# Will this change to a Trainium2 kernel pass its check?

The kernel runs 4 model parts in a row (deberta, fastc, griffin, zamba) on the 8 cores of one Trainium2 chip. It is written with Tile and Bass and kept as a source tree under src/, which a build step joins into one file. The check builds it, runs it in the instruction-level simulator with the race detector on, and compares the outputs with a reference. The source before the change passes.

## The change

~~~diff
--- a/src/common/warm.py
+++ b/src/common/warm.py
@@ -7,9 +7,11 @@
     k.nc.gpsimd.memset(k.sb("zeros", [128, N], BF)[:], 0.0)
 def keep(k, bank, count):
     on(k, k.ps(bank, [128, N], F32)[:], count)
-def follow(k, bank, tiles):
+def follow(k, bank, tiles, count=2):
     for tile in tiles:
-        k.nc.tensor.matmul(k.ps(bank, [128, 256], F32)[:], lhsT=k["ident32"][: tile.shape[0]], rhs=tile, start=True, stop=True)
+        ps = k.ps(bank, [128, 256], F32)
+        for _ in range(count):
+            k.nc.tensor.matmul(ps[:], lhsT=k["ident32"][: tile.shape[0]], rhs=tile, start=True, stop=True)
 def on(k, ps, count):
     for _ in range(count):
         k.nc.tensor.matmul(ps, lhsT=k["ident"][:], rhs=k["zeros"][:], start=True, stop=True)
--- a/src/griffin/mlp.py
+++ b/src/griffin/mlp.py
@@ -21,20 +21,23 @@
         k.nc.scalar.activation(out=gl[:], in_=t[:], func=AF.Gelu_apprx_tanh)
     def unit(self, m):
         self.k.nc.vector.tensor_tensor(out=self.hid[:, m, :], in0=self.ps[m, 1][:], in1=self.gl[m][:], op=ALU.mult)
-    def gated(self, first=lambda: None, second=lambda: None, third=lambda: None):
+    def gated(self, *between):
+        between = list(between)
+        def other():
+            if between:
+                between.pop(0)()
+        self.product(0, 0)
         self.product(0, 1)
+        other()
+        self.norm()
         self.gate(0)
-        self.product(1, 0)
-        first()
-        self.unit(0)
-        self.product(1, 1)
-        self.gate(1)
-        self.product(2, 0)
-        self.unit(1)
-        second()
-        self.product(2, 1)
-        third()
-        self.gate(2)
+        for m in (1, 2):
+            self.product(m, 0)
+            other()
+            self.unit(m - 1)
+            self.product(m, 1)
+            other()
+            self.gate(m)
         self.unit(2)
     def down(self):
         k, w, hid, part = self.k, self.k.stream.get("g_down"), self.hid, self.k.sb("g_part", [128, KD, HALF])
@@ -44,7 +47,7 @@
 def finish(k, half):
     here = slice(half * HALF, (half + 1) * HALF)
     y2T = k["y2T"] if half else k.sb("y2T", [128, TOKENS])
-    ps, y = k.ps(3 + half, [128, HALF], F32), k.sb("g_y", [128, HALF], F32)
+    ps, y = k.ps((6, 4)[half], [128, HALF], F32), k.sb("g_y", [128, HALF], F32)
     add_up(k, ps[:], k[f"g_got{half}"])
     k.nc.vector.tensor_tensor(out=y[:], in0=ps[:], in1=k[f"g_rb{half}"][:], op=ALU.mult)
     k.nc.vector.tensor_tensor(out=y2T[:, here], in0=y[:], in1=k["g_x1"][:, here], op=ALU.add)
--- a/src/griffin/recurrent.py
+++ b/src/griffin/recurrent.py
@@ -22,11 +22,11 @@
     act(out=thr[1][both], in_=extra[both], func=AF.Tanh, bias=hb[both, 2:3], scale=0.5)
     act(out=keep[1][e], in_=thr[1][e], func=AF.Exp, bias=hc[e, 1:2], scale=hc[e, 1:2])
     act(out=thi[:], in_=i[:], func=AF.Tanh, bias=hb[:, 1:2], scale=0.5)
-    return keep, (thi, thr[1][f])
+    return keep, (thi, thr[1][f]), [thr[0][:], keep[0][:], thr[1][both], keep[1][e], thi[:]]
 def scan(k, half, sums, ucs, sides):
     nc, dve = k.nc, k.nc.vector
     part = (MAIN, EXT)
-    keep, thi = decay(k, sums)
+    keep, thi, made = decay(k, sums)
     q, iu, trail = ([k.sb("g_" + x, [128, HALF], F32) for _ in part] for x in ("q", "iu", "trail"))
     for i, n in enumerate(part):
         dve.scalar_tensor_tensor(out=q[i][:n], in0=keep[i][:n], scalar=-0.25, in1=keep[i][:n], op0=ALU.mult, op1=ALU.mult)
@@ -45,6 +45,6 @@
         ts = k.sb("g_ts", [128, HALF])
         dve.tensor_tensor(out=ts[:n], in0=trail[i][:n], in1=sides[i][:n], op=ALU.mult)
         sends.append(lambda post=post, ts=ts: post(k, "t", half, ts))
-    k.t["g_trails"], k.t["g_made"] = trail, [keep[0][:], keep[1][:EXT], thi[0][:], trail[0][:]]
+    k.t["g_trails"], k.t["g_made"] = trail, [*made, trail[0][:]]
     return sends
 
--- a/src/schedule.py
+++ b/src/schedule.py
@@ -82,6 +82,7 @@
     g_inproj.prepare(k)
     z_inputs.build_rest(k)
     k.idle(8, True)
+    warm.keep(k, 7, 4)
     g_inproj.residual(k)
     parts = [g_inproj.project(k, half) for half in range(2)]
     k.window.deliver(k["y1"][:])
@@ -101,14 +102,10 @@
         send()
     k.idle(7)
     k.t["g_hiddens"] = hiddens = [g_mlp.Hidden(k, half, banks) for banks in [Banks(k, [0, 1, 2, 3])] for half in range(2)]
-    hiddens[0].product(0, 0)
-    hiddens[0].norm()
-    squares = []
-    hiddens[0].gated(lambda: squares.append(g_output.project(k, 1)))
-    g_output.send_squares(k, 1, squares[0])
+    squares, nothing = [], lambda: None
+    hiddens[0].gated(nothing, lambda: squares.append(g_output.project(k, 1)), lambda: g_output.send_squares(k, 1, squares[0]))
     k.table(ROOT)
     hiddens[0].down()
-    hiddens[1].norm()
 def zamba(k):
     y2, y3 = [export.columns(k, 2, 2, 128, half) for half in range(2)], [export.tile(k, "y3_all", 256) for _ in range(2)]
     last = k["g_hiddens"][1]
@@ -116,8 +113,7 @@
     def block():
         g_mlp.finish(k, 0)
         squares.append(z_inproj.gather(k))
-    last.product(0, 0)
-    last.gated(second=block, third=lambda: z_inproj.send_squares(k, squares[0]))
+    last.gated(lambda: None, block, lambda: z_inproj.send_squares(k, squares[0]))
     k.table(ROOT)
     z_inproj.prepare(k)
     last.down()
~~~

## Review

The diff moves hidden products, the norm call and PSUM banks in src/griffin/mlp.py. This look starts at that hunk: which banks does Hidden take, what does norm read and write, and what does finish allocate from bank 3 + half before the change?

~~~text
$ cat -n src/griffin/mlp.py | sed -n '1,60p'
1	from src.common import pipeline, rms
2	from src.common.kit import AF, ALU, BF, F32
3	from src.common.matmul import accumulate, add_up
4	from src.common.pipeline import Product
5	from src.griffin.config import D, EPS, HALF, KD, MH, TOKENS
6	N_BANK = 7
7	class Hidden:
8	    def __init__(self, k, half, banks):
9	        self.k, self.half, self.banks, self.ps, self.gl = k, half, banks, {}, {}
10	        self.hid = k.sb("g_hid", [128, MH, HALF])
11	    def product(self, m, up):
12	        k, w = self.k, self.k.stream.get("g_up" if up else "g_gate")
13	        ps = self.ps[m, up] = self.banks.take([128, HALF], F32)
14	        accumulate(k.nc, ps[:], [(w[:, f, m * 128 : (m + 1) * 128], k[f"g_hall{self.half}"][:, f, :]) for f in range(KD)])
15	    def norm(self):
16	        self.rb = self.k.t[f"g_rb{self.half}"] = rms.inverse(self.k, "g", N_BANK, self.k[f"g_ss{self.half}"], D, EPS)
17	    def gate(self, m):
18	        k, t = self.k, self.k.sb("g_t", [128, HALF], F32)
19	        gl = self.gl[m] = k.sb("g_gl", [128, HALF], F32)
20	        k.nc.vector.tensor_tensor(out=t[:], in0=self.ps[m, 0][:], in1=self.rb[:], op=ALU.mult)
21	        k.nc.scalar.activation(out=gl[:], in_=t[:], func=AF.Gelu_apprx_tanh)
22	    def unit(self, m):
23	        self.k.nc.vector.tensor_tensor(out=self.hid[:, m, :], in0=self.ps[m, 1][:], in1=self.gl[m][:], op=ALU.mult)
24	    def gated(self, first=lambda: None, second=lambda: None, third=lambda: None):
25	        self.product(0, 1)
26	        self.gate(0)
27	        self.product(1, 0)
28	        first()
29	        self.unit(0)
30	        self.product(1, 1)
31	        self.gate(1)
32	        self.product(2, 0)
33	        self.unit(1)
34	        second()
35	        self.product(2, 1)
36	        third()
37	        self.gate(2)
38	        self.unit(2)
39	    def down(self):
40	        k, w, hid, part = self.k, self.k.stream.get("g_down"), self.hid, self.k.sb("g_part", [128, KD, HALF])
41	        products = [Product([(w[:, m, f * 128 : (f + 1) * 128], hid[:, m, :]) for m in range(MH)], part[:, f, :]) for f in range(KD)]
42	        pipeline.run(k, f"g_down{self.half}", products, (4, 5, 6, 7), [w, hid, part], HALF)
43	        k.window.post(f"got{self.half}", part[:], rearrange="R p S t -> S p R t")
44	def finish(k, half):
45	    here = slice(half * HALF, (half + 1) * HALF)
46	    y2T = k["y2T"] if half else k.sb("y2T", [128, TOKENS])
47	    ps, y = k.ps(3 + half, [128, HALF], F32), k.sb("g_y", [128, HALF], F32)
48	    add_up(k, ps[:], k[f"g_got{half}"])
49	    k.nc.vector.tensor_tensor(out=y[:], in0=ps[:], in1=k[f"g_rb{half}"][:], op=ALU.mult)
50	    k.nc.vector.tensor_tensor(out=y2T[:, here], in0=y[:], in1=k["g_x1"][:, here], op=ALU.add)
51	def rows(k, half):
52	    ps, out = k.ps(6, [128, 2, 128], BF), k.sb("g_rows", [128, 2, 128])
53	    for a in range(2):
54	        k.nc.tensor.transpose(ps[:, a, :], k["y2T"][:, half * HALF + a * 128 : half * HALF + (a + 1) * 128], k["ident"][:])
55	    k.nc.vector.tensor_copy(out=out[:], in_=ps[:])
56	    return out
~~~

Hidden draws its PSUM from a Banks object, norm takes bank 7 through rms.inverse, and finish(k, 0) held bank 3 before the change. This look follows the src/schedule.py hunks: in which order do gather calls, hiddens, finish, squares and the warm calls stand?

~~~text
$ cat -n src/schedule.py | sed -n '66,145p'
66	    def behind_norm():
67	        rest()
68	        z_inputs.patterns(k)
69	    f_ffn.first(k, lambda: build_griffin(k), behind_norm)
70	    f_qkv.run(k, lambda: build_zamba(k))
71	    f_attention.run(k)
72	    f_output.run(k)
73	    f_conv.run(k)
74	    export.store(k, 0, y0)
75	    z_inputs.fold_weights(k)
76	    k.t["y1_root"] = y1 = export.rows(k, 1, 96, 512)
77	    g_inproj.expect(k, y1)
78	    f_ffn.second(k, lambda: (g_inputs.fold_weights(k), k.table(ROOT)))
79	    f_tail.run(k)
80	def griffin(k):
81	    g_inproj.gather(k)
82	    g_inproj.prepare(k)
83	    z_inputs.build_rest(k)
84	    k.idle(8, True)
85	    g_inproj.residual(k)
86	    parts = [g_inproj.project(k, half) for half in range(2)]
87	    k.window.deliver(k["y1"][:])
88	    export.store(k, 1, k["y1_root"])
89	    k.idle(3)
90	    g_channels.expect(k, **z_inproj.destinations(k))
91	    k.table(AF.Exp)
92	    sums = [g_recurrent.gates(k, half, banks) for half, banks in enumerate(((0, 1, 2), (3, 6, 7)))]
93	    sends = [g_recurrent.scan(k, half, sums[half], *parts[half]) for half in range(1)]
94	    for send in sends[0]:
95	        send()
96	    sends.append(g_recurrent.scan(k, 1, sums[1], *parts[1]))
97	    k.table(ROOT)
98	    warm.follow(k, 3, k["g_made"])
99	    g_output.send_squares(k, 0, g_output.project(k, 0))
100	    for send in sends[1]:
101	        send()
102	    k.idle(7)
103	    k.t["g_hiddens"] = hiddens = [g_mlp.Hidden(k, half, banks) for banks in [Banks(k, [0, 1, 2, 3])] for half in range(2)]
104	    hiddens[0].product(0, 0)
105	    hiddens[0].norm()
106	    squares = []
107	    hiddens[0].gated(lambda: squares.append(g_output.project(k, 1)))
108	    g_output.send_squares(k, 1, squares[0])
109	    k.table(ROOT)
110	    hiddens[0].down()
111	    hiddens[1].norm()
112	def zamba(k):
113	    y2, y3 = [export.columns(k, 2, 2, 128, half) for half in range(2)], [export.tile(k, "y3_all", 256) for _ in range(2)]
114	    last = k["g_hiddens"][1]
115	    squares = []
116	    def block():
117	        g_mlp.finish(k, 0)
118	        squares.append(z_inproj.gather(k))
119	    last.product(0, 0)
120	    last.gated(second=block, third=lambda: z_inproj.send_squares(k, squares[0]))
121	    k.table(ROOT)
122	    z_inproj.prepare(k)
123	    last.down()
124	    k.idle(len(k.jobs))
125	    def behind(i):
126	        if i == 0:
127	            z_ssd.split_run(k)
128	            z_inproj.residual(k)
129	            k.stream.advance("z.proj", k["z_h"][0:1, 0, 0:16])
130	        if i == 3:
131	            z_output.expect(k, *y2, *y3)
132	            z_ssd.token_columns(k)
133	            k.window.deliver(g_mlp.rows(k, 0)[:])
134	            export.store(k, 2, y2[0])
135	    z_inproj.project(k, behind)
136	    z_ssd.scaled_values(k)
137	    z_ssd.products(k)
138	    z_ssd.spreads(k)
139	    z_ssd.fades(k)
140	    def link(h):
141	        if h < 2:
142	            z_ssd.links(k, *((0, 1), (1, 3))[h])
143	    z_inproj.gates(k, link)
144	    mixes = [z_ssd.mix(k, t) for t in range(2)]
145	    g_mlp.finish(k, 1)
~~~

The schedule keeps norm before gate and shows both Hidden objects sharing one Banks ring of banks 0 to 3, while block now runs two products earlier. From k.ps and k.sb in the diff: which module do the src/schedule.py imports name for the slots?

~~~text
$ cat -n src/schedule.py | sed -n '1,65p'
1	from contextlib import ExitStack
2	from src.common import consts, export, mlp, warm
3	from src.common.arena import Arena, Banks
4	from src.common.counts import CountSets
5	from src.common.kit import AF, ROOT, Kit
6	from src.common.stream import Stream
7	from src.deberta import attention as d_attention
8	from src.deberta import inputs as d_inputs
9	from src.deberta import mlp as d_mlp
10	from src.deberta import output as d_output
11	from src.deberta import plan as d_plan
12	from src.deberta import qkv as d_qkv
13	from src.deberta.config import STAGES as D_STAGES
14	from src.fastc import attention as f_attention
15	from src.fastc import conv as f_conv
16	from src.fastc import ffn as f_ffn
17	from src.fastc import inputs as f_inputs
18	from src.fastc import output as f_output
19	from src.fastc import plan as f_plan
20	from src.fastc import qkv as f_qkv
21	from src.fastc import tail as f_tail
22	from src.fastc.config import STAGES as F_STAGES
23	from src.griffin import channels as g_channels
24	from src.griffin import inproj as g_inproj
25	from src.griffin import inputs as g_inputs
26	from src.griffin import mlp as g_mlp
27	from src.griffin import output as g_output
28	from src.griffin import plan as g_plan
29	from src.griffin import recurrent as g_recurrent
30	from src.griffin.config import STAGES as G_STAGES
31	from src.zamba import inproj as z_inproj
32	from src.zamba import inputs as z_inputs
33	from src.zamba import output as z_output
34	from src.zamba import plan as z_plan
35	from src.zamba import ssd as z_ssd
36	from src.zamba.config import STAGES as Z_STAGES
37	STAGES = D_STAGES + F_STAGES + G_STAGES + Z_STAGES
38	def load_inputs(k):
39	    d_inputs.load(k)
40	    f_inputs.load(k)
41	def load_later_inputs(k):
42	    g_inputs.load(k)
43	    z_inputs.load(k)
44	def build_griffin(k):
45	    k["g_cols_"].build(k, 4)
46	    g_inputs.build(k)
47	    k.table(ROOT)
48	def build_zamba(k):
49	    k["z_cols_"].build(k, 6)
50	    z_inputs.build(k)
51	def deberta(k):
52	    d_inputs.turn_x(k)
53	    d_qkv.first(k)
54	    d_attention.run(k)
55	    k.rank("scalar")
56	    k.table(ROOT)
57	    f_inputs.patterns(k)
58	    f_inputs.spread_tables(k)
59	    z_inputs.load_steps(k)
60	    load_later_inputs(k)
61	    d_output.run(k)
62	    return d_mlp.run(k, lambda: f_inputs.build(k), lambda: f_inputs.turn(k))
63	def fastc(k, rest):
64	    y0 = export.rows(k, 0, 96, 768)
65	    f_qkv.expect(k, y0)
~~~

Lines 1 to 65 of src/schedule.py name src.common.arena as the home of Arena and Banks; slot release is not shown there. This look asks how PSUM banks and SBUF slots are assigned and shared.

~~~text
$ cat -n src/common/arena.py | sed -n '1,80p'
1	import random
2	from concourse import bass
3	SBUF_BYTES = 192 * 1024
4	BANK_BYTES = 2048
5	BANKS = 8
6	ALIGN = 32
7	TRIES = 400
8	class Span:
9	    def __init__(self, name, nbytes, first, last=None, copies=1):
10	        self.name, self.first, self.last, self.copies = name, first, last or first, copies
11	        self.nbytes = -(-nbytes // ALIGN) * ALIGN
12	def lay_out(spans, stages):
13	    at = {s: i for i, s in enumerate(stages)}
14	    named = {}
15	    for s in spans:
16	        one = named.setdefault(s.name, (s.nbytes, s.copies, []))
17	        assert one[:2] == (s.nbytes, s.copies) and at[s.first] <= at[s.last], s.name
18	        one[2].append((at[s.first], at[s.last]))
19	    def size(item):
20	        return item[1][0] * item[1][1]
21	    def life(item):
22	        return sum(b - a + 1 for a, b in item[1][2])
23	    seed = random.Random(1)
24	    for _ in range(TRIES):
25	        by_size, by_life, noise = seed.uniform(0.5, 2.5), seed.uniform(0, 3), seed.uniform(0, 1)
26	        order = sorted(named.items(), key=lambda x: -(size(x) ** by_size) * life(x) ** by_life * seed.uniform(1 - noise / 2, 1 + noise))
27	        plan, peak = place(order)
28	        if peak <= SBUF_BYTES:
29	            return plan
30	    use = [sum(size(item) for item in named.items() if any(a <= i <= b for a, b in item[1][2])) // 1024 for i in range(len(stages))]
31	    raise AssertionError(f"no plan fits: KB used by stage are {dict(zip(stages, use))}")
32	def place(items):
33	    placed, plan = [], {}
34	    for name, (nbytes, copies, lives) in items:
35	        size = nbytes * copies
36	        busy = sorted((o, o + n) for o, n, other in placed if any(x <= b and a <= y for a, b in lives for x, y in other))
37	        off = 0
38	        for lo, hi in busy:
39	            if off + size <= lo:
40	                break
41	            off = max(off, hi)
42	        placed.append((off, size, lives))
43	        plan[name] = (off, nbytes, copies)
44	    return plan, max(o + n for o, n, _ in placed)
45	class Arena:
46	    def __init__(self, tc, stack, spans, stages):
47	        self.plan = lay_out(spans, stages)
48	        self.turn = {}
49	        self.sbuf = stack.enter_context(tc.tile_pool(name="arena", bufs=1))
50	        self.psum = stack.enter_context(tc.tile_pool(name="banks", bufs=1, space=bass.MemoryType.PSUM))
51	    def sb(self, name, shape, dtype):
52	        off, nbytes, copies = self.plan[name]
53	        i = self.turn.get(name, 0)
54	        self.turn[name] = i + 1
55	        return self.sbuf.tile(shape, dtype, name=f"{name}_{i}", tag=f"{name}_{i}", offset=off + nbytes * (i % copies))
56	    def ps(self, bank, shape, dtype):
57	        i = self.turn["bank"] = self.turn.get("bank", 0) + 1
58	        return self.psum.tile(shape, dtype, name=f"ps{i}", tag=f"ps{i}", offset=bank * BANK_BYTES)
59	class Banks:
60	    def __init__(self, kit, banks, width=1):
61	        self.kit, self.banks, self.width, self.i = kit, banks, width, 0
62	    def take(self, shape, dtype):
63	        bank = self.banks[self.i % len(self.banks)]
64	        self.i += 1
65	        return self.kit.ps(bank, shape, dtype)
~~~

In src/common/arena.py each sb name rotates through its planned copies and ps puts each tile at its bank offset. The diff widens g_made in src/griffin/recurrent.py: which slices, dtypes and names do thr, keep and thi have, and is any renewed before follow reads it?

~~~text
$ cat -n src/griffin/recurrent.py | sed -n '1,52p'
1	from src.common.kit import AF, ALU, F32
2	from src.common.matmul import accumulate
3	from src.griffin import channels
4	from src.griffin.config import EXT, HALF, KR, MAIN
5	TINY = 1e-30
6	def gates(k, half, banks):
7	    w, every, out = k.stream.get("g_ri"), k[f"g_u{half}"], []
8	    for (at, n), bank in zip(((0, MAIN), (2 * MAIN, 2 * EXT), (MAIN, MAIN)), banks):
9	        ps = k.ps(bank, [128, HALF], F32)
10	        accumulate(k.nc, ps[:n], [(w[:, c, at : at + n], every[:, c, :]) for c in range(KR)])
11	        out.append(ps)
12	    return out
13	def decay(k, sums):
14	    act, hb, hc = k.nc.scalar.activation, k["g_hb"], k["g_hc"]
15	    thr, keep = ([k.sb("g_" + n, [128, HALF], F32) for _ in range(2)] for n in ("thr", "keep"))
16	    thi = k.sb("g_thi", [128, HALF], F32)
17	    r, extra, i = sums
18	    e, f = slice(0, EXT), slice(EXT, 2 * EXT)
19	    act(out=thr[0][:], in_=r[:], func=AF.Tanh, bias=hb[:, 0:1], scale=0.5)
20	    act(out=keep[0][:], in_=thr[0][:], func=AF.Exp, bias=hc[:, 0:1], scale=hc[:, 0:1])
21	    both = slice(0, 2 * EXT)
22	    act(out=thr[1][both], in_=extra[both], func=AF.Tanh, bias=hb[both, 2:3], scale=0.5)
23	    act(out=keep[1][e], in_=thr[1][e], func=AF.Exp, bias=hc[e, 1:2], scale=hc[e, 1:2])
24	    act(out=thi[:], in_=i[:], func=AF.Tanh, bias=hb[:, 1:2], scale=0.5)
25	    return keep, (thi, thr[1][f])
26	def scan(k, half, sums, ucs, sides):
27	    nc, dve = k.nc, k.nc.vector
28	    part = (MAIN, EXT)
29	    keep, thi = decay(k, sums)
30	    q, iu, trail = ([k.sb("g_" + x, [128, HALF], F32) for _ in part] for x in ("q", "iu", "trail"))
31	    for i, n in enumerate(part):
32	        dve.scalar_tensor_tensor(out=q[i][:n], in0=keep[i][:n], scalar=-0.25, in1=keep[i][:n], op0=ALU.mult, op1=ALU.mult)
33	        dve.tensor_scalar(out=q[i][:n], in0=q[i][:n], scalar1=0.25, scalar2=TINY, op0=ALU.add, op1=ALU.max)
34	    for i, n in enumerate(part):
35	        nc.scalar.activation(out=q[i][:n], in_=q[i][:n], func=AF.Sqrt)
36	    e = slice(0, EXT)
37	    dve.tensor_scalar(out=iu[1][e], in0=thi[1], scalar1=1.0, scalar2=None, op0=ALU.add)
38	    dve.tensor_tensor(out=iu[1][e], in0=iu[1][e], in1=ucs[1][e], op=ALU.mult)
39	    dve.scalar_tensor_tensor(out=iu[0][:], in0=thi[0][:], scalar=1.0, in1=ucs[0][:], op0=ALU.add, op1=ALU.mult)
40	    sends = []
41	    for i, (n, post) in enumerate(zip(part, (channels.post_main, channels.post_extra))):
42	        start = k["g_trails"][i][:n, HALF - 1 :] if half else 0.0
43	        dve.tensor_tensor(out=iu[i][:n], in0=iu[i][:n], in1=q[i][:n], op=ALU.mult)
44	        dve.tensor_tensor_scan(out=trail[i][:n], data0=keep[i][:n], data1=iu[i][:n], initial=start, op0=ALU.mult, op1=ALU.add)
45	        ts = k.sb("g_ts", [128, HALF])
46	        dve.tensor_tensor(out=ts[:n], in0=trail[i][:n], in1=sides[i][:n], op=ALU.mult)
47	        sends.append(lambda post=post, ts=ts: post(k, "t", half, ts))
48	    k.t["g_trails"], k.t["g_made"] = trail, [keep[0][:], keep[1][:EXT], thi[0][:], trail[0][:]]
49	    return sends
~~~

Slices in src/griffin/recurrent.py show both runs from 0 to 2*EXT, thr, keep and thi are F32, and no sb call stands between scan and follow that renews them, leaving their lifetime in the plan open. The diff's warm calls and bank 3, 6, 7 uses also need it: which spans and which k.ps or rms.inverse banks are listed for griffin, zamba and common?

~~~text
$ grep -rnE '"zeros"|"g_thr"|"g_thi"|"g_keep|k\.ps\([^b]|rms\.inverse|N_BANK|g_rb|g_ss|"g_sq|warm\.|def inverse' src
src/griffin/output.py:8:    ps = k.ps(6, [128, HALF], F32)
src/griffin/inproj.py:19:    ps, row = k.ps(7, [128, OWN], F32), k.sb("g_row", [1, OWN], F32)
src/griffin/inproj.py:24:    ps, rb = k.ps(6 + half, [128, HALF], F32), k.sb("g_rin", [128, HALF], F32)
src/griffin/mlp.py:6:N_BANK = 7
src/griffin/mlp.py:16:        self.rb = self.k.t[f"g_rb{self.half}"] = rms.inverse(self.k, "g", N_BANK, self.k[f"g_ss{self.half}"], D, EPS)
src/griffin/mlp.py:47:    ps, y = k.ps(3 + half, [128, HALF], F32), k.sb("g_y", [128, HALF], F32)
src/griffin/mlp.py:49:    k.nc.vector.tensor_tensor(out=y[:], in0=ps[:], in1=k[f"g_rb{half}"][:], op=ALU.mult)
src/griffin/mlp.py:52:    ps, out = k.ps(6, [128, 2, 128], BF), k.sb("g_rows", [128, 2, 128])
src/griffin/recurrent.py:16:    thi = k.sb("g_thi", [128, HALF], F32)
src/griffin/plan.py:19:        s("g_ss8", 2 * HROW, "g.proj", "g.end", copies=2), s("g_got", KD * HROW, "g.proj", "z.ssd", copies=2),
src/griffin/channels.py:12:        k.t[f"g_hall{h}"], k.t[f"g_ss{h}"], k.t[f"g_got{h}"] = k.sb("g_hall", [128, KD, HALF]), k.sb("g_ss8", [8, HALF], F32), k.sb("g_got", [128, KD, HALF])
src/griffin/channels.py:13:        names |= {f"hall{h}": k[f"g_hall{h}"][:], f"ss{h}": k[f"g_ss{h}"][:], f"got{h}": k[f"g_got{h}"][:]}
src/deberta/inputs.py:43:        warm.keep(k, 3, 3)
src/deberta/attention.py:36:        warm.keep(k, 1, 2)
src/schedule.py:98:    warm.follow(k, 3, k["g_made"])
src/schedule.py:155:    warm.keep(k, 4, 6)
src/schedule.py:163:        spans = consts.spans(STAGES[0], STAGES[-1]) + warm.spans(STAGES[0], STAGES[-1]) + mlp.spans("d.mlp", "f.ffn2") + d_plan.spans() + f_plan.spans() + g_plan.spans() + z_plan.spans()
src/common/warm.py:5:    return [Span("zeros", 2 * N, first, last)]
src/common/warm.py:7:    k.nc.gpsimd.memset(k.sb("zeros", [128, N], BF)[:], 0.0)
src/common/warm.py:15:        k.nc.tensor.matmul(ps, lhsT=k["ident"][:], rhs=k["zeros"][:], start=True, stop=True)
src/common/mlp.py:15:    first(k, b, hT, hid, [k.ps(i, [128, CHUNK], F32) for i in wide], [k.ps(i, [128, TILES, hT.shape[2]], BF) for i in turned])
src/common/rms.py:27:def inverse(k, prefix, bank, every, count, eps):
src/common/consts.py:13:    warm.build(k)
src/common/fold.py:10:        ps = k.ps(BANKS[kt % 2], [128, 512], F32)
src/common/fold.py:21:        ps = k.ps(BANKS[0], [128, n_k, n], F32)
src/common/softmax.py:26:        self.sc = [k.ps(2 * i, [128, 1024], F32) for i in range(SLOTS)]
src/common/softmax.py:27:        self.tr = [k.ps(4 + i, [128, KT, QT], BF) for i in range(2)]
src/common/softmax.py:100:            inst = self.nc.tensor.matmul(self.banks[self.spare][:], lhsT=self.k["ident"][:], rhs=self.k["zeros"][:], start=True, stop=True)
src/common/norms.py:14:    warm.keep(k, WARM_BANK, dummies)
src/fastc/inputs.py:47:        ps = k.ps(2 + i, [128, 768], BF)
src/fastc/conv.py:32:    ps = k.ps(0, [128, D], F32)
src/fastc/attention.py:35:    tiles = [k[n] for n in ("f_kT", "f_va", "f_hall", "f_cols", "zeros")] + [*k["f_qTs"], out, *banks, k.stream.get("f_qkv")]
src/fastc/attention.py:44:    warm.keep(k, 3, 9)
src/fastc/qkv.py:62:    warm.keep(k, 3, WAIT)
src/zamba/output.py:13:    ps, x = k.ps(6, [128, TT, OWN], BF), k.sb("z_xrows", [128, TT, OWN])
src/zamba/output.py:29:    ps, out = k.ps(t, [128, OWN], F32), k.sb("y3", [128, OWN])
src/zamba/inproj.py:27:    rb = rms.inverse(k, "z", 6, k["z_ss8"], BLOCK, EPS)
src/zamba/ssd.py:8:    ps, cols = k.ps(7, [128, 2, 2 * HEADS], F32), k.sb("z_run", [128, 2, 2 * HEADS], F32)
~~~

The grep shows zeros spanning every stage and bank 7 also taken at src/griffin/inproj.py line 19 and, for half 1, line 24; g_rb spans were not shown. From that result: does prepare keep bank 7 or its sum unread until residual or project, which would collide with the new warm.keep on bank 7?

~~~text
$ cat -n src/griffin/inproj.py | sed -n '1,66p'
1	from src.common import norms
2	from src.common.arena import Banks
3	from src.common.kit import AF, ALU, F32, ds
4	from src.common.matmul import accumulate
5	from src.common.taps import convolve
6	from src.griffin import channels
7	from src.griffin.config import BLOCK, EPS, EXT, HALF, KB, MAIN, OWN, PAD, TOKENS
8	def expect(k, root):
9	    k.open(root, h=k.sb("g_h", [128, KB // 2, 2 * 768])[:], rs=k.sb("g_rs", [1, 768], F32)[:], **channels.channel_tiles(k, "u"))
10	def gather(k):
11	    nc, y1 = k.nc, k["y1"]
12	    y1T, sq, ss = k.sb("g_y1T", [128, KB // 2, OWN, 2]), k.sb("g_ysq", [OWN, BLOCK]), k.sb("ln_mv", [128, 2], F32)
13	    def evac(lo, ps):
14	        nc.vector.tensor_copy(out=y1T[:].rearrange("p k t j -> p k j t"), in_=ps[:].rearrange("p (k j) t -> p k j t", j=2))
15	    norms.turn(k, Banks(k, [6]), y1[:], KB, evac)
16	    k.window.post("h", y1T[:].rearrange("p k t j -> p k (t j)"), repeat="R p k f -> S p k (R f)")
17	    nc.scalar.activation(out=sq[:], in_=y1[:], func=AF.Square, accum_out=ss[:OWN, 0:1])
18	    rstd = norms.rstd_of(k, ss[:OWN, 0:1], OWN, EPS, 1.0 / BLOCK)
19	    ps, row = k.ps(7, [128, OWN], F32), k.sb("g_row", [1, OWN], F32)
20	    nc.tensor.matmul(ps[:1], lhsT=rstd, rhs=k["ident32"][:OWN, :OWN], start=True, stop=True)
21	    nc.vector.tensor_copy(out=row[:], in_=ps[:1])
22	    k.window.post("rs", row[:], repeat="R p t -> S p (R t)")
23	def spread(k, half):
24	    ps, rb = k.ps(6 + half, [128, HALF], F32), k.sb("g_rin", [128, HALF], F32)
25	    k.nc.tensor.matmul(ps[:], lhsT=k["ones32"][:1], rhs=k["g_rs"][:, half * HALF : (half + 1) * HALF], start=True, stop=True)
26	    k.nc.scalar.copy(out=rb[:], in_=ps[:])
27	    return rb[:]
28	def prepare(k):
29	    k.t["g_us"] = [k.sb("g_u", [128, TOKENS + PAD]) for _ in range(2)]
30	    cols = k["g_cols_"]
31	    for t, n, bias in ((k["g_us"][0], MAIN, cols.at("b_u")), (k["g_us"][1], EXT, cols.at("yu_e", part=slice(EXT, 2 * EXT)))):
32	        k.nc.vector.tensor_scalar(out=t[:n, :PAD], in0=bias.broadcast_to([n, PAD]), scalar1=-1.0, scalar2=None, op0=ALU.mult)
33	def residual(k):
34	    f = k.rank("gpsimd") % 4
35	    own = k["g_h"][:].rearrange("p k (t j) -> p k t j", j=2)[:, ds(f // 2, 1), :TOKENS, ds(f % 2, 1)]
36	    k.nc.gpsimd.tensor_copy(out=k.sb("g_x", [128, TOKENS])[:], in_=own)
37	def project(k, half):
38	    nc, cols, wf, h, u, cb = k.nc, k["g_cols_"], k["g_wf"], k["g_h"], k["g_us"], k["g_cb"]
39	    banks, first = Banks(k, [0, 1, 2, 3]), half * HALF
40	    rb = spread(k, half)
41	    def product(at, n):
42	        ps = banks.take([128, HALF], F32)
43	        accumulate(nc, ps[:n], [(wf[:, f, at : at + n], norms.pair_part(h, f, first, HALF)) for f in range(KB)])
44	        return ps
45	    here = slice(PAD + first, PAD + first + HALF)
46	    side, uc = ([k.sb(name, [128, HALF]) for _ in range(2)] for name in ("g_side", "g_uc"))
47	    pu = product(MAIN, MAIN)
48	    nc.vector.tensor_tensor(out=u[0][:, here], in0=pu[:], in1=rb, op=ALU.mult)
49	    pe = product(2 * MAIN, 2 * EXT)
50	    nc.vector.tensor_tensor(out=u[1][:EXT, here], in0=pe[EXT : 2 * EXT], in1=rb[EXT : 2 * EXT], op=ALU.mult)
51	    conv = Banks(k, [4, 5])
52	    for i, (diag, n, post) in enumerate((("g_diag", MAIN, channels.post_main), ("g_diag_e", EXT, channels.post_extra))):
53	        ps = conv.take([128, HALF], F32)
54	        convolve(k, ps[:n], k[diag][:], u[i][:n, first : first + HALF + PAD], HALF)
55	        nc.vector.tensor_scalar(out=uc[i][:n], in0=ps[:n], scalar1=cb[:n, i : i + 1], scalar2=None, op0=ALU.add)
56	        post(k, "u", half, uc[i])
57	    py = product(0, MAIN)
58	    for i, (ps, n, bias) in enumerate(((py, MAIN, cols.at("b_y")), (pe, EXT, cols.at("yu_e", part=slice(0, EXT))))):
59	        t = k.sb("g_ty", [128, HALF], F32)
60	        nc.vector.tensor_tensor(out=t[:n], in0=ps[:n], in1=rb[:n], op=ALU.mult)
61	        nc.scalar.activation(out=side[i][:n], in_=t[:n], func=AF.Gelu_apprx_tanh, bias=bias, scale=1.0)
62	    return uc, side
~~~

The same grep names src/griffin/plan.py, where g_ss8 lives to g.end and g_got to z.ssd. The diff's g_thr, g_thi, g_gl and the g_rb that finish reads depend on this plan: how many copies has each, and through which stages does each live?

~~~text
$ cat -n src/griffin/plan.py | sed -n '1,40p'
1	from src.common import rms
2	from src.common.arena import Span
3	from src.common.columns import Columns, row, rows_of
4	from src.common.kit import ds
5	from src.common.stream import Load
6	from src.griffin.config import CH, D, HALF, HID, KB, KD, KR, MAIN, MH, OWN, PAD, PART, TAPS, TOKENS
7	ROW = TOKENS * 2
8	HROW = HALF * 2
9	def spans():
10	    s = Span
11	    out = [
12	        s("g_y1T", KB * OWN * 2, "g.in"), s("g_ysq", 512 * 2, "g.in"), s("g_row", OWN * 4, "g.in"), s("g_rs", 768 * 4, "f.ffn2", "g.proj"), s("g_rin", 2 * HROW, "g.proj", copies=2), s("g_ty", 2 * HROW, "g.proj", copies=2),
13	        s("g_h", KB * 768 * 2, "f.ffn2", "g.proj"), s("g_x", ROW, "g.proj", "g.mlp"), s("g_cb", 8, "f.ffn1", "g.proj"), s("g_bt", 4, "f.ffn1"),
14	        s("g_wf", KB * 2 * CH * 2, "f.ffn2", "g.proj"), s("g_gains", 2 * KB * 256, "f.ffn1", "f.ffn2"), s("g_diag", TAPS * 256, "f.ffn1", "g.proj"), s("g_diag_e", TAPS * 64, "f.ffn1", "g.proj"),
15	        s("g_hc", 8, "f.ffn1", "g.scan"), s("g_hb", 16, "f.ffn1", "g.scan"),
16	        s("g_side", HROW, "g.proj", "g.scan", copies=4), s("g_u", (TOKENS + PAD) * 2, "g.in", "g.proj", copies=2), s("g_uc", HROW, "g.proj", "g.scan", copies=4),
17	        s("g_uall", KR * HROW, "f.ffn2", "g.gate", copies=2), s("g_ts", HROW, "g.scan", "g.mlp", copies=4), s("g_tall", KR * HROW, "g.proj", "g.mlp", copies=2),
18	        s("g_x1", 2 * ROW, "g.out", "z.out"), s("g_x1g", HROW, "g.out", "g.mlp", copies=2), s("g_hall", KD * HROW, "g.proj", "g.end", copies=2),
19	        s("g_ss8", 2 * HROW, "g.proj", "g.end", copies=2), s("g_got", KD * HROW, "g.proj", "z.ssd", copies=2),
20	        s("g_t", 2 * HROW, "g.mlp", "g.end", copies=2), s("g_gl", 2 * HROW, "g.mlp", "g.end", copies=2),
21	        s("g_hid", MH * HROW, "g.mlp", "z.in", copies=2), s("g_part", KD * HROW, "g.down", "z.in", copies=2), s("g_y", 2 * HROW, "g.end", "z.ssd", copies=2), s("y2T", ROW, "g.end", "z.out"), s("g_rows", HROW, "z.proj", "z.out", copies=2),
22	    ]
23	    out += [s("g_" + n, 2 * HROW, "g.gate", "g.scan", copies=2) for n in ("thr", "thi", "keep", "q", "iu")] + [s("g_trail", 2 * HROW, "g.gate", "g.scan", copies=4)]
24	    out += Columns.spans("g_cols", 26, "d.out", "f.ffn1", "g.end")
25	    return out + rms.spans("g", HALF, "g.out", "z.ssd", 2)
26	def runs(k, engine):
27	    r = k.rank(engine)
28	    return (r * MAIN, MAIN), (r * PART + 8 * MAIN, PART), (r * PART + 9 * MAIN, PART)
29	def columns(k, engine):
30	    main, *extra = runs(k, engine)
31	    def v(name, run=None):
32	        ap = k.ins["griffin_" + name]
33	        return ap if run is None else ap[ds(*run)]
34	    def taps(run):
35	        return v("taps")[:, ds(*run)]
36	    entries = [("g_a", rows_of(v("g_a"))), ("taps", [(0, taps(main))]), ("taps_e", [(i * PART, taps(e)) for i, e in enumerate(extra)])]
37	    entries += [(n, row(v(n, main))) for n in ("b_y", "b_u", "b_r", "b_i", "rate")] + [(n, row(v(n))) for n in ("b_o", "g_m")]
38	    entries += [(n + m + "_e", row(*(v("b_" + x, e) for x in (n, m) for e in extra))) for n, m in ("yu", "ri")]
39	    return Columns("g_cols", entries + [("rate_e", row(*(v("rate", e) for e in extra)))])
40	def loads(k):
~~~

In src/griffin/inproj.py, prepare takes no PSUM and bank 7's row sum is copied in gather at line 21. The plan gives thr, thi and keep two copies through g.scan and g_gl two copies. From project and the moved send_squares in src/griffin/output.py: which banks, tiles and engine work do they place inside gated?

~~~text
$ cat -n src/griffin/output.py | sed -n '1,50p'
1	from src.common import rms
2	from src.common.kit import ALU, F32
3	from src.common.matmul import accumulate
4	from src.griffin.config import HALF, KR, TOKENS
5	def project(k, half):
6	    every, nc, cols, w, here = k[f"g_t{half}"], k.nc, k["g_cols_"], k.stream.get("g_wo"), slice(half * HALF, (half + 1) * HALF)
7	    x1 = k["g_x1"] if half else k.sb("g_x1", [128, TOKENS], F32)
8	    ps = k.ps(6, [128, HALF], F32)
9	    accumulate(nc, ps[:], [(w[:, c, :], every[:, c, :]) for c in range(KR)])
10	    x1g = k.sb("g_x1g", [128, HALF])
11	    nc.vector.scalar_tensor_tensor(out=x1[:, here], in0=ps[:], scalar=cols.at("b_o"), in1=k["g_x"][:, here], op0=ALU.add, op1=ALU.add)
12	    nc.vector.tensor_scalar(out=x1g[:], in0=x1[:, here], scalar1=cols.at("g_m"), scalar2=None, op0=ALU.mult)
13	    k.window.post(f"hall{half}", x1g[:], repeat="R p t -> S p R t")
14	    return rms.squares(k, "g", x1[:, here])
15	def send_squares(k, half, sq):
16	    k.window.post(f"ss{half}", rms.add_squares(k, "g", 7, sq)[:], repeat="R p t -> S (R p) t")
~~~

The lines printed do not yet show the banks of z_inproj.gather, called in block, and of z_inproj.send_squares; the diff moves block and send_squares two products earlier in zamba. From the names in src/schedule.py lines 116 to 122: which PSUM banks, tiles and posts do gather and send_squares use, and can they meet finish(k, 0) in bank 6?

~~~text
$ cat -n src/zamba/inproj.py | sed -n '1,50p'
1	from src.common import rms
2	from src.common.arena import Banks
3	from src.common.kit import AF, ALU, F32, ds
4	from src.common.matmul import accumulate
5	from src.common.taps import convolve
6	from src.zamba.config import BLOCK, CH, EPS, HEADS, KB, PAD, STATE, TILES, TOKENS
7	def destinations(k):
8	    return {"z_h": k.sb("z_h", [128, KB, TOKENS])[:], "z_ss": k.sb("z_ss8", [8, TOKENS], F32)[:]}
9	def gather(k):
10	    own = k["y2T"][:, :TOKENS]
11	    k.window.post("z_h", own, repeat="R p t -> S p R t")
12	    return rms.squares(k, "z", own, True)
13	def send_squares(k, sq):
14	    k.window.post("z_ss", rms.add_squares(k, "z", 7, sq)[:], repeat="R p t -> S (R p) t")
15	def residual(k):
16	    k.nc.gpsimd.tensor_copy(out=k.sb("z_x", [128, 2, TOKENS])[:], in_=k["z_h"][:, ds((k.rank("gpsimd") % 4) * 2, 2), :])
17	def product(k, bank, at, n):
18	    ps = bank.take([128, TOKENS], F32)
19	    accumulate(k.nc, ps[:n], [(k["z_wf"][:, f, at : at + n], k["z_h"][:, f, :]) for f in range(KB)])
20	    return ps
21	def prepare(k):
22	    k.nc.gpsimd.memset(k.sb("z_u", [128, TILES, TOKENS + PAD + 1])[:, :, :PAD], 0.0)
23	def project(k, between):
24	    nc, u, uc = k.nc, k["z_u"], k.sb("z_uc", [128, TILES, TOKENS])
25	    banks, conv, taken = k.t.setdefault("z_banks", Banks(k, [0, 1, 2, 3])), Banks(k, [4, 5]), {}
26	    small = product(k, banks, 2 * CH + 2 * STATE, HEADS)
27	    rb = rms.inverse(k, "z", 6, k["z_ss8"], BLOCK, EPS)
28	    sums = [product(k, banks, CH + i * 128, 128) for i in range(2)]
29	    dt = step_sizes(k, small, rb)
30	    k.table(AF.Exp)
31	    def leave(i):
32	        nc.vector.tensor_tensor(out=u[:, i, PAD : PAD + TOKENS], in0=sums[i][:], in1=rb[:], op=ALU.mult)
33	    def silu(i):
34	        ps, th = taken[i]
35	        nc.vector.scalar_tensor_tensor(out=uc[:, i, :], in0=th[:], scalar=1.0, in1=ps[:], op0=ALU.add, op1=ALU.mult)
36	    leave(0)
37	    for i in range(TILES):
38	        if i + 2 < TILES:
39	            sums.append(product(k, banks, CH + (i + 2) * 128, 128))
40	        if i + 1 < TILES:
41	            leave(i + 1)
42	        if i == 0:
43	            running_sums(k, dt)
44	        ps, th = taken[i] = conv.take([128, TOKENS], F32), k.sb("z_ct", [128, TOKENS], F32)
45	        convolve(k, ps[:], k["z_diag"][:, i], u[:, i], TOKENS)
46	        nc.scalar.activation(out=th[:], in_=ps[:], func=AF.Tanh)
47	        if i:
48	            silu(i - 1)
49	        between(i)
50	    silu(TILES - 1)
~~~

The grep gave src/common/rms.py line 27 as the start of inverse, called by norm with bank 7. The change places norm after two products and before block: which tiles, copies, bank and activation does inverse use, and does it leave an older rb readable for finish(k, 0)?

~~~text
$ cat -n src/common/rms.py | sed -n '1,50p'
1	from src.common.arena import Span
2	from src.common.kit import AF, ALU, BF, F32, ROOT
3	def spans(prefix, n, first, last, factors=1, wide=1, sums=1):
4	    return [Span(f"{prefix}_sq", 2 * n * wide, first, last, copies=2), Span(f"{prefix}_ss", 4 * n, first, last, copies=sums),
5	            Span(f"{prefix}_rms", 4 * n // 128, first, last, copies=sums), Span(f"{prefix}_rb", 4 * n, first, last, copies=factors)]
6	def squares(k, prefix, tile, on_dve=False):
7	    sq = k.sb(f"{prefix}_sq", list(tile.shape), BF)
8	    if on_dve:
9	        k.nc.vector.tensor_tensor(out=sq[:], in0=tile, in1=tile, op=ALU.mult)
10	    else:
11	        k.nc.scalar.activation(out=sq[:], in_=tile, func=AF.Square)
12	    return sq
13	def add_squares(k, prefix, bank, sq):
14	    n, pieces = sq.shape[-1], [sq[:]] if len(sq.shape) == 2 else [sq[:, i, :] for i in range(sq.shape[1])]
15	    ps, row = k.ps(bank, [128, n], F32), k.sb(f"{prefix}_ss", [1, n], F32)
16	    for i, piece in enumerate(pieces):
17	        k.nc.tensor.matmul(ps[:1], lhsT=k["ones"][:, 0:1], rhs=piece, start=i == 0, stop=i == len(pieces) - 1)
18	    k.nc.vector.tensor_copy(out=row[:], in_=ps[:1])
19	    return row
20	def factors(k, prefix, bank, every, count, eps):
21	    tiles = every.shape[1] // 128
22	    ps, r = k.ps(bank, [128, tiles], F32), k.sb(f"{prefix}_rms", [128, tiles], F32)
23	    for t in range(tiles):
24	        k.nc.tensor.matmul(ps[:, t : t + 1], lhsT=every[:, t * 128 : (t + 1) * 128], rhs=k["ones8"][:, 0:1], start=True, stop=True)
25	    k.nc.scalar.activation(out=r[:], in_=ps[:], func=ROOT, bias=k[f"eps{eps}"][:], scale=1.0 / count)
26	    return r
27	def inverse(k, prefix, bank, every, count, eps):
28	    n = every.shape[1]
29	    ps, rb = k.ps(bank, [128, n], F32), k.sb(f"{prefix}_rb", [128, n], F32)
30	    k.nc.tensor.matmul(ps[:], lhsT=k["ones8"][:], rhs=every[:], start=True, stop=True)
31	    k.nc.scalar.activation(out=rb[:], in_=ps[:], func=ROOT, bias=k[f"eps{eps}"][:], scale=1.0 / count)
32	    return rb
~~~

Lines read give inverse two g_rb copies, g_output.project bank 6, squares bank 7 and z_inproj.gather no bank, so finish(k, 0) follows down in bank 6. Norm of half 1 now reads ss1 after hall1. From k.window.post in those files: do arrivals have separate semaphores per name, or one count that another arrival can reach?

~~~text
$ grep -rnE 'class .*Window|def (post|deliver|open|expect|arriv|land|close)|alloc_semaphore|semaphore\(|wait_ge|\.then_inc|wait_op|remote_sem|window *=|arrived|def (add_up|run|table|idle)\(' src/common
src/common/kit.py:13:        self.arena = self.stream = self.window = self.counts = None
src/common/kit.py:24:    def table(self, func):
src/common/kit.py:28:    def idle(self, count, act_only=False):
src/common/kit.py:31:    def open(self, *roots, **dsts):
src/common/kit.py:34:        self.window = Window(self, dsts, roots)
src/common/stream.py:31:        self.sems = [kit.tc.alloc_semaphore(f"ring{i}") for i in range(SEMAPHORES)]
src/common/stream.py:43:        self.start(self.aside[name], self.kit.nc.gpsimd, self.kit.tc.alloc_semaphore("aside_" + name))
src/common/stream.py:50:                queue.dma_start(out=tile[where], in_=src).then_inc(sem, DMA_DONE)
src/common/stream.py:60:        sem = tc.alloc_semaphore(self.name) if self.queue is self.kit.nc.gpsimd else self.kit.stream.ring()
src/common/stream.py:64:                self.queue.dma_start(out=out, in_=in_).then_inc(sem, DMA_DONE)
src/common/counts.py:8:        inst.then_inc(self.sems[engine], 1)
src/common/counts.py:15:        self.engines[engine].wait_ge(self.sems[mark[0]], mark[1])
src/common/counts.py:21:        self.sets = [{e: kit.tc.alloc_semaphore(f"{e}{i}") for e in ENGINES} for i in range(SETS)]
src/common/matmul.py:29:def add_up(k, ps, got):
src/common/exchange.py:17:class Window:
src/common/exchange.py:24:    def post(self, name, src, **pattern):
src/common/exchange.py:26:        inc = cc.remote_dma_broadcast_einops(dst, src, remote_sem=sem, **pattern)
src/common/exchange.py:28:    def deliver(self, src, i=0):
src/common/exchange.py:32:            cc.remote_dma(root.place(rank), src, remote_sem=sem, pid=pa.pnc, routing_id=pa.rid, dma_engine_mask=mask)
src/common/exchange.py:35:    def close(self):
src/common/softmax.py:31:    def run(self, name, plan, tiles, early=()):
src/common/pipeline.py:5:def run(k, name, products, banks, tiles, n):
~~~

The grep did not decide whether each name has its own semaphore: it shows post and remote_sem=sem in src/common/exchange.py lines 24 to 26, not where sem is chosen. That arrival hazard stays open, as does the release of banks inside pipeline.run. Does the check confirm that the banks, tile copies and call order that were read leave the changed kernel passing?

## Verdict

1. The change adds warm.keep on bank 7, doubles and widens follow, moves norm, both send_squares and block, and puts finish(k, 0) in bank 6.
2. warm.keep: the earlier bank 7 row sum is copied out at inproj.py:21, prepare takes no PSUM, and spread(1) takes bank 7 later. zeros spans every stage (schedule.py:163). Closed.
3. follow: thr, keep and thi are F32 with two copies through g.scan (plan.py:23). schedule.py:97-98 renews none before follow, and both slices start at 0. Closed on stale tiles.
4. Hidden banks: half 0 takes 0,1,2,3,0,1 and half 1 takes 2,3,0,1,2,3. Each earlier sum's gate or unit precedes its bank's next product. g_gl keeps two copies, and unit(m-1) precedes gate(m+1). Closed.
5. finish(k, 0) in bank 6 follows down's banks 4 to 7. z_inproj.gather takes no PSUM and send_squares takes bank 7. finish(k, 1) stays in bank 4. The release inside pipeline.run was not read; open, likely covered by tiles.
6. rb: two g_rb copies (plan.py:25, rms.py:29) keep rb0 for finish(k, 0) after norm of half 1.
7. Order: got0 is posted in hiddens[0].down before block waits, and posts keep the order hall1, ss1, got0, z_h, z_ss, got1. The weightiest risk is half 1 reading hall1 before ss1. Separate semaphores are likely but not read; open. No failure was found.

Forecast: passes.

## The check

~~~text
tile_stack_deberta_fastc_griffin_zamba.py: 50 modules, 2083 lines
Relative error of output 0 in the simulator: 3.491e-03
Relative error of output 1 in the simulator: 4.755e-03
Relative error of output 2 in the simulator: 7.027e-03
Relative error of output 3 in the simulator: 8.076e-03
1 passed
~~~

## What the pass rests on

The check passed; it does not show which lines guard it, and it does not print arrival semaphores, which stay unread. From the arena's psum.tile with an offset: block runs while unit(0) has not yet read bank 3, so bank 6 in finish matters. Where do the libraries say when an overlapped tile is released?

~~~text
$ grep -rnE 'deadlocked waiting|potentially conflicting|def release|overlap|last_use|released' lib/concourse
(library or docs, not printed)
~~~

The listing in lib/concourse points to tile_rust.pyi lines 75 to 174 and tile_pool_deps_rust.pyi line 15, but does not state the rule of release. Do the docs pages say when a new tile at occupied bytes waits for the old tile's last use?

~~~text
$ grep -rnE 'deadlock|releas|last (use|access|read)|same (bytes|memory|slot)|offset=' docs
(library or docs, not printed)
~~~

The grep in docs points to docs/trainium-docs/programming-models/02-tile.md lines 48 to 62 for tiles placed by offset: the first write of such a tile waits for the last use of tiles that were written before on those bytes. If the old tile still has a read in later program order, do these lines say whether that read is a cycle or a bad read?

~~~text
$ cat -n docs/trainium-docs/programming-models/02-tile.md | sed -n '44,66p'
(library or docs, not printed)
~~~

For tiles placed by offset, the page's line 48 answers that the first write of a tile waits for the last use of tiles written before on those bytes, and line 62 that the compile stops at a single instruction whose input is in one tile and whose output goes to a different tile sharing those bytes. A cycle through VectorE needs program order to hold between finish's read and unit(0). From the page's talk of scheduling: does src/ fix the instruction order by hand?

~~~text
$ grep -rnE 'manual_schedule|TileContext|schedule=|priority|in_order' src
src/schedule.py:163:        stack.enter_context(tc.manual_schedule())
~~~

In the grep, src/schedule.py line 163 enters tc.manual_schedule, so program order likely holds on each engine. Half 0 draws six banks, so half 1's products (0, 0), (0, 1) and (1, 0) draw banks 2, 3 and 0. Does block at its new place survive finish(k, 0) in its former bank 3?

Bank 6 for finish(k, 0) guards the live sum ps[0, 1] of half 1 in bank 3. In the changed order block runs after product(1, 0) and before unit(0), which is the reader of ps[0, 1]. With finish in bank 3, the first matmul of add_up waits for the last use of ps[0, 1], which is unit(0) on VectorE. Under manual_schedule unit(0) stands behind finish's VectorE multiply, which waits for add_up. That closes a cycle, and the build should refuse it as a deadlock.

~~~diff
--- a/src/griffin/mlp.py
+++ b/src/griffin/mlp.py
@@ -47,7 +47,7 @@
 def finish(k, half):
     here = slice(half * HALF, (half + 1) * HALF)
     y2T = k["y2T"] if half else k.sb("y2T", [128, TOKENS])
-    ps, y = k.ps((6, 4)[half], [128, HALF], F32), k.sb("g_y", [128, HALF], F32)
+    ps, y = k.ps((3, 4)[half], [128, HALF], F32), k.sb("g_y", [128, HALF], F32)
     add_up(k, ps[:], k[f"g_got{half}"])
     k.nc.vector.tensor_tensor(out=y[:], in0=ps[:], in1=k[f"g_rb{half}"][:], op=ALU.mult)
     k.nc.vector.tensor_tensor(out=y2T[:, here], in0=y[:], in1=k["g_x1"][:, here], op=ALU.add)
~~~

Likely a deadlock at the build: Tile's scheduler should report add_up's first write in bank 3 waiting for the release of half 1's ps[0, 1], whose last reader unit(0) stands behind finish on VectorE. No core should run.

~~~text
tile_stack_deberta_fastc_griffin_zamba.py: 50 modules, 2083 lines
E   concourse.bass_interp.DeadlockException: Deadlock detected!
E   Tile ps174_4143 (needed by I-4145, InstMatmult from src/common/matmul.py:7) is waiting for a slot of tag 'ps174' (without tag= or offset=, a tile's tag is its name) of pool 'banks' (bufs=1); live tiles on the bytes of that tag's free slots: ps171_4116.
E   If tiles on the same bytes must be live at the same time, give one of them other bytes, for example with offset= or a larger ring window.
Core 0 deadlocked waiting for tile slot ps174_4143 (space=PSUM, bytes=262144, tag=Some("ps174_banks_100")) in I-4145
(cores stuck: [0]; every core's waits and its program are in check.log)
1 failed
~~~

## Why

In src/griffin/mlp.py, gated of half 1 now calls block after product(1, 0) and before unit(0). Half 1's ps[0, 1], in bank 3, is then still unread, and finish(k, 0) takes bank 6 instead of its former bank 3. The changed kernel passed. With only that bank set back to 3, the build stopped with a deadlock: tile ps174 waited for a slot while ps171 was live on its bytes. The VectorE cycle through finish's multiply and unit(0) is inferred from the source order; the message does not print it. The runs do not isolate the warm calls, norm's move or the arrival waits. Here finish(k, 0) in bank 3 held with block after unit(0), in the source before the change, failed with block before it, and at that earlier place held in bank 6.

Read before the verdict: src/griffin/mlp.py:1-60, src/schedule.py:66-145, src/schedule.py:1-65, src/common/arena.py:1-80, src/griffin/recurrent.py:1-52, src/griffin/inproj.py:1-66, src/griffin/plan.py:1-40, src/griffin/output.py:1-50, src/zamba/inproj.py:1-50, src/common/rms.py:1-50.
